# Will this change to a Trainium2 kernel pass its check?

The kernel runs 3 model parts in a row (persimmon, moonl, qwen317) on the 8 cores of one Trainium2 chip. It is written with Tile and Bass and kept as a source tree under src/, which a build step joins into one file. The check builds it, runs it in the instruction-level simulator with the race detector on, and compares the outputs with a reference. The source before the change passes.

## The change

~~~diff
--- a/src/persimmon/norm_in.py
+++ b/src/persimmon/norm_in.py
@@ -41,11 +41,12 @@
         for _ in range(n):
             last = job.pe.matmul(bank.f32, x[:, :128], x[:, :512], start=True, stop=True)
         self.warmed = job.P.tick(last)
-    def stats(self, t):
-        job, room, x = self.job, self.rooms.next(), getattr(self.job.mem, f"input{t}")
+    def stats(self, t, parts=range(4)):
+        job, x = self.job, getattr(self.job.mem, f"input{t}")
+        room = self.rooms.next() if parts.start == 0 else self.tile[t][1]
         job.touch(room.t, x)
         hold(job.dve, job.x_marks[t], room.free)
-        self.tile[t] = x, room, part_stats(job, [(i, x[:, 512 * i : 512 * i + 512]) for i in range(4)], room.t[:])
+        self.tile[t] = x, room, part_stats(job, [(i, x[:, 512 * i : 512 * i + 512]) for i in parts], room.t[:])
     def root(self, t):
         x, room, last = self.tile[t]
         self.job.touch(room.t)
--- a/src/persimmon/opening.py
+++ b/src/persimmon/opening.py
@@ -16,11 +16,12 @@
         plan.load_norm_columns(job, columns)
         tables.load_identity(job)
         plan.load_projections(job, 0)
-        tables.load(job)
+        plan.load_rows(job, self.rows)
         plan.load_tile(job, 1)
         plan.load_projections(job, 1)
+        tables.load(job)
         plan.load_tile(job, 2)
-        plan.load_rows(job, self.rows, self.angles)
+        plan.load_angles(job, self.angles)
         plan.load_own_rows(job, 0, batches[0])
         self.own = [[b.landed()] for b in batches]
         norms.constants(job)
@@ -36,21 +37,16 @@
         norm_in.columns(job, columns.landed())
         self.entry.norm(0)
         self.enter(0)
-        tables.cast_rest(job)
+        spread_rows(job, self.rows.landed(), self.angles.landed(), self.banks(2))
         measured = norm_in.measure_own(job, self.own[1])
-        self.entry.stats(1)
+        self.entry.stats(1, range(0, 2))
         normed = norm_in.norm_own(job, measured)
-        self.entry.root(1)
-        self.entry.norm(1)
-        self.entry.warm(m.banks[5], 7)
+        self.entry.stats(1, range(2, 4))
+        self.entry.warm(m.banks[5], 5)
         self.part(0, range(0, 8))
         job.touch(m.firstT1)
         marks, _ = norm_in.flip(job, m.normed1, norm_in.ROWS, m.firstT1, normed, m.banks[4:6])
         job.result([m.firstT1], marks)
-    def spread(self, vectors):
-        tables.vectors(self.job, vectors)
-        spread_rows(self.job, self.rows.landed(), self.angles.landed(), self.banks(2))
-        turn_tables(self.job)
     def arrange(self):
         marks = norm_in.arrange(self.job)
         plan.load_weights(self.job, marks[-2:])
@@ -73,20 +69,25 @@
         self.entry.flip(t, self.mem.banks[6:8])
     def projections(self, vectors):
         e = self.entry
+        turn_tables(self.job)
+        e.root(1)
+        tables.cast_rest(self.job)
+        self.part(0, range(8, 16))
+        e.norm(1)
+        self.enter(1)
+        tables.vectors(self.job, vectors)
         e.stats(2)
-        self.part(0, range(8, 16))
-        self.enter(1)
-        self.spread(vectors)
+        self.part(1, range(0, 8))
+        self.begin(0)
         e.root(2)
         e.norm(2)
-        self.begin(0)
-        self.part(1, range(0, 8))
+        self.part(1, range(8, 16))
         self.enter(2)
-        self.part(1, range(8, 16))
         self.measure(0)
         self.begin(1)
+        self.part(2, range(0, 8))
         self.finish(0)
-        self.part(2, range(0, 12))
+        self.part(2, range(8, 12))
         self.flip(0, 7)
         self.part(2, range(12, 16))
         self.arrange()
--- a/src/persimmon/plan.py
+++ b/src/persimmon/plan.py
@@ -90,15 +90,17 @@
     for j, n in enumerate("qkv"):
         w = job.ins[f"persimmon_w_{n}"].rearrange("(p k) c -> p k c", k=16)
         job.wqkv_marks[part].append(job.stream.load(m.wqkv[:, j, ks, :], w[:, ks, :]))
-def load_rows(job, batch, angles):
+def load_rows(job, batch):
     m, ins, at = job.mem, job.ins, 0
-    job.touch(m.small_rows, m.angles)
+    job.touch(m.small_rows)
     for n in ("b_q", "b_k", "b_v", "g_qn", "g_kn"):
         src = ins[f"persimmon_{n}"].rearrange("(o c) -> o c", o=1)
         batch.load(m.small_rows[:, at : at + src.shape[1]], src)
         at += src.shape[1]
+def load_angles(job, batch):
+    job.touch(job.mem.angles)
     for j, n in enumerate(("cos", "sin")):
-        angles.load(m.angles[:, j], ins[f"persimmon_{n}"].rearrange("(t p) c -> p t c", p=128))
+        batch.load(job.mem.angles[:, j], job.ins[f"persimmon_{n}"].rearrange("(t p) c -> p t c", p=128))
 def load_weights(job, after):
     m, ins, load = job.mem, job.ins, job.stream.load
     job.touch(m.wo, m.wup, m.wdn1)
--- a/src/persimmon/rotate.py
+++ b/src/persimmon/rotate.py
@@ -14,13 +14,12 @@
     hold(pe, job.ones_ready, landed, *(b.free for b in banks))
     pe.matmul(banks[0].f32, m.ones[:1, :], m.small_rows[:, :512], start=True, stop=True)
     full = job.P.tick(pe.matmul(banks[1].f32[:, :384], m.ones[:1, :], m.small_rows[:, 512:], start=True, stop=True))
-    hold(job.dve, full)
-    banks[0].free = job.V.tick(job.dve.tensor_copy(m.qkv_bias[:, :512], banks[0].f32))
     hold(job.act, full)
+    gains = m.head_gain[:].rearrange("p j e -> p (j e)")
+    job.act.activation(gains, banks[1].f32[:, 256:384], Act.Copy)
     job.act.activation(m.qkv_bias[:, 512:], banks[1].f32[:, :256], Act.Copy)
-    gains = m.head_gain[:].rearrange("p j e -> p (j e)")
-    banks[1].free = job.A.tick(job.act.activation(gains, banks[1].f32[:, 256:384], Act.Copy))
-    job.spread_marks = [banks[0].free, banks[1].free]
+    banks[0].free = banks[1].free = job.A.tick(job.act.activation(m.qkv_bias[:, :512], banks[0].f32, Act.Copy))
+    job.spread_marks = [banks[0].free]
     job.angles_landed = angles_landed
 def tables(job):
     m, pool, G = job.mem, job.pool, job.G
~~~

## Review

The diff moves calls between methods of src/persimmon/opening.py, splits stats of input tile 1 into two halves and moves the spread of rows ahead. What is the whole order of calls in opening.py before the change, and which marks and banks do the moved calls receive?

~~~text
$ cat -n src/persimmon/opening.py | sed -n '1,80p'
1	from src.common import norms, tables
2	from src.common.stream import Batch
3	from src.persimmon import norm_in, plan
4	from src.persimmon.qkv import project
5	from src.persimmon.rotate import Rotation, clear, ones, spread_rows
6	from src.persimmon.rotate import tables as turn_tables
7	class Opening:
8	    def __init__(self, job):
9	        m = self.mem = job.mem
10	        self.job, job.x_marks, job.wqkv_marks = job, [], [[], []]
11	        batches = [Batch(job, engine, f"own_rows{half}") for half, engine in enumerate((job.sp, job.act))]
12	        columns, self.rows, self.angles = (Batch(job, job.sp, f"{n}_landed") for n in ("columns", "rows", "angles"))
13	        job.act.preload_act_table_set("natural_log_exp_and_others")
14	        plan.load_own_rows(job, 1, batches[1])
15	        plan.load_tile(job, 0)
16	        plan.load_norm_columns(job, columns)
17	        tables.load_identity(job)
18	        plan.load_projections(job, 0)
19	        tables.load(job)
20	        plan.load_tile(job, 1)
21	        plan.load_projections(job, 1)
22	        plan.load_tile(job, 2)
23	        plan.load_rows(job, self.rows, self.angles)
24	        plan.load_own_rows(job, 0, batches[0])
25	        self.own = [[b.landed()] for b in batches]
26	        norms.constants(job)
27	        ones(job)
28	        job.v_marks, job.qkT_marks = [None] * 6, [None] * 6
29	        clear(job)
30	        self.entry, self.rotation, self.sets, self.full = norm_in.Entry(job), Rotation(job), {}, {}
31	        self.flipped = self.entry.flipped
32	        self.entry.warm(m.banks[7], 8)
33	        self.entry.stats(0)
34	        self.entry.root(0)
35	        tables.cast(job)
36	        norm_in.columns(job, columns.landed())
37	        self.entry.norm(0)
38	        self.enter(0)
39	        tables.cast_rest(job)
40	        measured = norm_in.measure_own(job, self.own[1])
41	        self.entry.stats(1)
42	        normed = norm_in.norm_own(job, measured)
43	        self.entry.root(1)
44	        self.entry.norm(1)
45	        self.entry.warm(m.banks[5], 7)
46	        self.part(0, range(0, 8))
47	        job.touch(m.firstT1)
48	        marks, _ = norm_in.flip(job, m.normed1, norm_in.ROWS, m.firstT1, normed, m.banks[4:6])
49	        job.result([m.firstT1], marks)
50	    def spread(self, vectors):
51	        tables.vectors(self.job, vectors)
52	        spread_rows(self.job, self.rows.landed(), self.angles.landed(), self.banks(2))
53	        turn_tables(self.job)
54	    def arrange(self):
55	        marks = norm_in.arrange(self.job)
56	        plan.load_weights(self.job, marks[-2:])
57	        self.flipped.update(dict.fromkeys(range(3, 6), marks))
58	    def banks(self, t):
59	        return (self.mem.banks[t], self.mem.banks[3 + t]) if t < 3 else (self.mem.banks[1], self.mem.banks[3])
60	    def part(self, t, blocks):
61	        self.full[t] = project(self.job, t, self.flipped[t], *self.banks(t), blocks)
62	    def quarter(self, t, i):
63	        self.part(t, range(4 * i, 4 * i + 4))
64	    def begin(self, t):
65	        self.sets[t] = self.rotation.begin(t, self.full[t], *self.banks(t))
66	    def measure(self, t):
67	        self.rotation.measure(self.sets[t])
68	    def finish(self, t):
69	        self.rotation.finish(self.sets[t])
70	    def flip(self, t, bank):
71	        self.rotation.flip(t, self.sets[t], self.mem.banks[bank])
72	    def enter(self, t):
73	        self.entry.flip(t, self.mem.banks[6:8])
74	    def projections(self, vectors):
75	        e = self.entry
76	        e.stats(2)
77	        self.part(0, range(8, 16))
78	        self.enter(1)
79	        self.spread(vectors)
80	        e.root(2)
~~~

Lines 58-59 give banks(2) as banks 2 and 5, and lines 45 and 48 use bank 5 for warm and banks 4:6 for flip; the changed spread_rows precedes both. Hazards from this: bank 5 reuse between spread and warm, room rotation with split stats, late tables. How do Entry, its rooms and warm in src/persimmon/norm_in.py wait?

~~~text
$ cat -n src/persimmon/norm_in.py | sed -n '1,80p'
1	from concourse import mybir
2	from src.common.flip import flip_rows
3	from src.common.norms import layer_stats, part_stats
4	from src.common.order import Ring, Slot, hold
5	from src.persimmon.config import BLOCKS, EPS
6	Op, Act = mybir.AluOpType, mybir.ActivationFunctionType
7	ROWS = 48
8	ON_ACT = (2, 5, 8, 11, 14)
9	def columns(job, landed):
10	    m = job.mem
11	    job.touch(m.norm_cols16, m.norm_cols)
12	    hold(job.dve, landed)
13	    job.norm_cols_ready = job.V.tick(job.dve.tensor_copy(m.norm_cols[:], m.norm_cols16[:]))
14	def measure_own(job, arrived):
15	    m, x = job.mem, job.mem.rows1[:ROWS, :]
16	    job.touch(m.rows1, m.room)
17	    hold(job.dve, *arrived)
18	    last = part_stats(job, [(i, x[:, 512 * i : 512 * i + 512]) for i in range(4)], m.room[:ROWS, :])
19	    return layer_stats(job, last, EPS, m.room[:ROWS, :])
20	def norm_own(job, measured):
21	    m, (mean, scale, ready) = job.mem, measured
22	    job.touch(m.rows1, m.normed1, m.room)
23	    hold(job.dve, ready)
24	    return job.V.tick(job.dve.tensor_scalar(m.normed1[:], m.rows1[:ROWS, :], mean, scale, Op.subtract, Op.mult))
25	def flip(job, src, rows, out, normed, banks, each=None):
26	    m = job.mem
27	    job.touch(src, m.norm_cols)
28	    hold(job.dve, job.norm_cols_ready)
29	    hold(job.act, job.norm_cols_ready)
30	    block = lambda k: src[:].rearrange("p (c k) -> p k c", k=BLOCKS)[:, k, :]
31	    gain, bias = m.norm_cols[:, 0, :], m.norm_cols[:, 1, :]
32	    return flip_rows(job, block, rows, BLOCKS, banks, out, gain, bias, (normed, job.tables_ready), room=m.first_room, each=each)
33	class Entry:
34	    def __init__(self, job):
35	        m = job.mem
36	        self.job, self.rooms, self.tile, self.flipped = job, Ring([Slot(m.room2), Slot(m.room_b)]), {}, {}
37	    def warm(self, bank, n):
38	        job, x = self.job, self.job.mem.input0
39	        job.touch(x, bank.pair)
40	        hold(job.pe, job.x_marks[0])
41	        for _ in range(n):
42	            last = job.pe.matmul(bank.f32, x[:, :128], x[:, :512], start=True, stop=True)
43	        self.warmed = job.P.tick(last)
44	    def stats(self, t):
45	        job, room, x = self.job, self.rooms.next(), getattr(self.job.mem, f"input{t}")
46	        job.touch(room.t, x)
47	        hold(job.dve, job.x_marks[t], room.free)
48	        self.tile[t] = x, room, part_stats(job, [(i, x[:, 512 * i : 512 * i + 512]) for i in range(4)], room.t[:])
49	    def root(self, t):
50	        x, room, last = self.tile[t]
51	        self.job.touch(room.t)
52	        self.tile[t] = x, room, layer_stats(self.job, last, EPS, room.t[:])
53	    def norm(self, t):
54	        job, dve = self.job, self.job.dve
55	        x, room, (mean, scale, ready) = self.tile[t]
56	        job.touch(x, room.t)
57	        hold(dve, ready, self.warmed)
58	        room.free = job.V.tick(dve.tensor_scalar(x[:], x[:], mean, scale, Op.subtract, Op.mult))
59	    def flip(self, t, banks):
60	        job, (x, room, _) = self.job, self.tile[t]
61	        job.touch(job.mem.hT)
62	        out = job.mem.hT[:, :, 128 * t : 128 * t + 128]
63	        self.flipped[t] = []
64	        flip(job, x, 128, out, room.free, banks, self.flipped[t])
65	def arrange(job):
66	    m, marks = job.mem, []
67	    src = m.first1
68	    job.touch(m.hT)
69	    for k in range(BLOCKS):
70	        dst = m.hT[:, k, 384:].rearrange("p (t r i) -> p r t i", t=3, r=8)
71	        part = src[:, :, k, :].rearrange("p r (t i) -> p r t i", i=16)
72	        if k in ON_ACT:
73	            marks.append(job.A.tick(job.act.activation(dst, part, Act.Copy)))
74	        else:
75	            marks.append(job.V.tick(job.dve.tensor_copy(dst, part)))
76	    job.result([src], [marks[-1], marks[-2]])
77	    return marks
~~~

The read showed rooms alternating room2 and room_b, and that warm (lines 37-43) holds only x_marks[0] and touches bank.pair, not bank.free. Hazards: warm on bank 5 may overwrite what spread_rows still reads; cast_rest and tables.load move later; the split room. What does spread_rows in src/persimmon/rotate.py hold, who reads bank 5, and who consumes spread_marks?

~~~text
$ cat -n src/persimmon/rotate.py | sed -n '1,80p'
1	from concourse import mybir
2	from src.common.norms import inverse_root
3	from src.common.order import Ring, hold
4	from src.persimmon.config import EPS, HEAD, SCALE, TILES, TURN
5	Op, Act = mybir.AluOpType, mybir.ActivationFunctionType
6	AX = mybir.AxisListType
7	PARTS = ((slice(0, TURN), slice(TURN, 2 * TURN), -1.0), (slice(TURN, 2 * TURN), slice(0, TURN), 1.0))
8	def ones(job):
9	    job.touch(job.mem.ones)
10	    job.ones_ready = job.V.tick(job.dve.memset(job.mem.ones[:], 1.0))
11	def spread_rows(job, landed, angles_landed, banks):
12	    m, pe = job.mem, job.pe
13	    job.touch(m.ones, m.small_rows, m.qkv_bias, m.head_gain, *(b.pair for b in banks))
14	    hold(pe, job.ones_ready, landed, *(b.free for b in banks))
15	    pe.matmul(banks[0].f32, m.ones[:1, :], m.small_rows[:, :512], start=True, stop=True)
16	    full = job.P.tick(pe.matmul(banks[1].f32[:, :384], m.ones[:1, :], m.small_rows[:, 512:], start=True, stop=True))
17	    hold(job.dve, full)
18	    banks[0].free = job.V.tick(job.dve.tensor_copy(m.qkv_bias[:, :512], banks[0].f32))
19	    hold(job.act, full)
20	    job.act.activation(m.qkv_bias[:, 512:], banks[1].f32[:, :256], Act.Copy)
21	    gains = m.head_gain[:].rearrange("p j e -> p (j e)")
22	    banks[1].free = job.A.tick(job.act.activation(gains, banks[1].f32[:, 256:384], Act.Copy))
23	    job.spread_marks = [banks[0].free, banks[1].free]
24	    job.angles_landed = angles_landed
25	def tables(job):
26	    m, pool, G = job.mem, job.pool, job.G
27	    job.touch(m.turn_a, m.turn_b, m.angles, m.head_gain)
28	    hold(pool, *job.spread_marks, job.angles_landed)
29	    cos, sin = m.angles[:, 0], m.angles[:, 1]
30	    for j, scale in ((0, SCALE), (1, 1.0)):
31	        every = lambda cut: m.head_gain[:, j, cut].unsqueeze(1).broadcast_to([128, TILES, cut.stop - cut.start])
32	        rest = slice(2 * TURN, HEAD)
33	        for to, other, sign in PARTS:
34	            pool.tensor_tensor(m.turn_a[:, :, j, to], cos, every(to), Op.mult)
35	            last = G.tick(pool.tensor_tensor(m.turn_b[:, :, j, to], sin, every(other), Op.mult))
36	            hold(pool, last)
37	            last = G.tick(pool.tensor_scalar(m.turn_b[:, :, j, to], m.turn_b[:, :, j, to], sign * scale, None, Op.mult))
38	        last = G.tick(pool.tensor_copy(m.turn_a[:, :, j, rest], every(rest)))
39	        if scale != 1.0:
40	            hold(pool, last)
41	            last = G.tick(pool.tensor_scalar(m.turn_a[:, :, j, :], m.turn_a[:, :, j, :], scale, None, Op.mult))
42	    job.turn_ready = last
43	def clear(job):
44	    m = job.mem
45	    job.touch(m.qz)
46	    for half in range(2):
47	        other = slice(64 - 64 * half, 128 - 64 * half)
48	        job.q_cleared = job.G.tick(job.pool.memset(m.qz[other, half::2, :], 0.0))
49	        hold(job.pool, job.q_cleared)
50	class Scratch:
51	    def __init__(self, m, i):
52	        self.qk, self.turned, self.squares = (getattr(m, f"{n}{i}") for n in ("qk", "turned", "squares"))
53	        self.crossed, self.qkr, self.sums = (getattr(m, f"{n}{i}") for n in ("crossed", "qkr", "qk_sums"))
54	        self.squared = self.reduced = self.summed = self.flipped = self.ready = None
55	class Rotation:
56	    def __init__(self, job):
57	        self.job, self.sets = job, Ring([Scratch(job.mem, i) for i in range(2)])
58	    def begin(self, t, full, qk_bank, v_bank):
59	        job, m, s = self.job, self.job.mem, self.sets.next()
60	        dve, act, pool = job.dve, job.act, job.pool
61	        job.touch(m.qkv_bias, m.v, m.turn_a, m.turn_b, qk_bank.pair, v_bank.pair)
62	        job.touch(s.qk, s.turned, s.squares, s.crossed)
63	        hold(dve, full, s.squared, s.summed, *job.spread_marks)
64	        flat = s.qk[:].rearrange("p h e -> p (h e)")
65	        qk = qk_bank.free = job.V.tick(dve.tensor_tensor(flat, qk_bank.f32, m.qkv_bias[:, :512], Op.add))
66	        hold(act, qk, s.reduced)
67	        s.squared = job.A.tick(act.activation(s.squares[:], s.qk[:], Act.Square))
68	        v_bank.free = job.V.tick(dve.tensor_tensor(m.v[:, t, :], v_bank.f32[:, :256], m.qkv_bias[:, 512:], Op.add))
69	        job.v_marks[t] = v_bank.free
70	        four = lambda ap: ap.rearrange("p (j h) e -> p j h e", j=2)
71	        spread = lambda ap: ap.unsqueeze(2).broadcast_to([128, 2, 4, ap.shape[-1]])
72	        hold(pool, qk, job.turn_ready, s.ready)
73	        turned = job.G.tick(pool.tensor_tensor(four(s.turned[:]), four(s.qk[:]), spread(m.turn_a[:, t]), Op.mult))
74	        for to, other, _ in PARTS:
75	            crossed = four(s.crossed[:, :, to])
76	            last = job.G.tick(pool.tensor_tensor(crossed, four(s.qk[:, :, other]), spread(m.turn_b[:, t, :, to]), Op.mult))
77	        hold(pool, turned, last)
78	        both = s.turned[:, :, : 2 * TURN]
79	        s.summed = job.G.tick(pool.tensor_tensor(both, both, s.crossed[:], Op.add))
80	        return s
~~~

In the diff spread_rows ends with two ACT copies of bank 5 and one of bank 2, and the mark of the last one goes into free of both banks, which warm never reads; in the listing, begin (line 63) and tables (line 28) consume spread_marks. The imports name src.common.order as the source of hold. What do hold, Slot and Ring do, and does anything there add an order on its own?

~~~text
$ cat -n src/common/order.py | sed -n '1,80p'
1	from typing import NamedTuple
2	class Mark(NamedTuple):
3	    sem: object
4	    n: int
5	class Clock:
6	    def __init__(self, tc, name):
7	        self.sem, self.n = tc.alloc_semaphore(name), 0
8	    def tick(self, inst):
9	        inst.then_inc(self.sem, 1)
10	        self.n += 1
11	        return Mark(self.sem, self.n)
12	    def last(self):
13	        return Mark(self.sem, self.n)
14	class Known:
15	    counts = {}
16	    @classmethod
17	    def nothing(cls):
18	        cls.counts = {}
19	def hold(engine, *marks):
20	    latest = {}
21	    for m in marks:
22	        if m is not None and m.n > Known.counts.get((id(engine), id(m.sem)), 0):
23	            if id(m.sem) not in latest or m.n > latest[id(m.sem)].n:
24	                latest[id(m.sem)] = m
25	    for key, m in latest.items():
26	        Known.counts[id(engine), key] = m.n
27	        engine.wait_ge(m.sem, m.n)
28	class Ring:
29	    def __init__(self, items):
30	        self.items, self.k = list(items), 0
31	    def next(self):
32	        self.k += 1
33	        return self.items[(self.k - 1) % len(self.items)]
34	class Slot:
35	    def __init__(self, t):
36	        self.t, self.free = t, None
~~~

The file shows hold as an explicit wait that is skipped when the engine already waited for that count; nothing there adds orders by itself. The name touch in warm and spread_rows is not defined there. Where in src are touch, the result method, bank.free, pair and the f32 view defined or set, so that implied orders on bank 5 can be judged?

~~~text
$ grep -rnE 'def touch|def result|\.pair\b|\.free = |\.free\b|self\.f32|class Bank|def clock|Known|critical|tile_critical|def load\b' src
src/qwen317/project.py:8:    job.touch(m.h3T, m.wq3, m.wkv3, m.qk3, m.v3, m.turned3, m.crossed3, m.junk3, m.qkr3, m.stats3, m.turn3, bank.pair)
src/qwen317/project.py:9:    hold(pe, job.h3_ready, bank.free, *job.wqkv3_marks)
src/qwen317/project.py:21:    bank.free = V.tick(dve.scalar_tensor_tensor(q, out[:, HEAD:256], m.stats3[:, 14:15], q, Op.mult, Op.add))
src/qwen317/project.py:22:    hold(act, bank.free)
src/qwen317/project.py:27:    hold(dve, bank.free, job.turn3_ready)
src/qwen317/enter.py:15:    job.touch(m.x3T, m.h3T, m.squares3, m.twice3, m.width_gain3, bank.pair)
src/qwen317/enter.py:16:    hold(pe, job.turn3_ready, bank.free)
src/qwen317/enter.py:24:    bank.free = V.tick(dve.tensor_copy(flat[:RUN, :], bank.f32[:RUN, :]))
src/qwen317/enter.py:25:    hold(dve, bank.free)
src/qwen317/enter.py:35:    job.touch(m.squares3, m.ones3, m.stats3, m.pick, bank.pair)
src/qwen317/enter.py:36:    hold(pe, job.squares3_ready, job.turn3_ready, bank.free)
src/qwen317/enter.py:40:    bank.free = scaled = inverse_root(job, s(1), bank.f32[:ROWS, 0:1], 1.0 / WIDTH, EPS, job.P.tick(last))
src/qwen317/finish.py:27:    job.touch(m.table16, *(b.pair for b in used))
src/qwen317/finish.py:29:        hold(pe, bank.free)
src/qwen317/finish.py:38:    job.touch(m.table16, m.y2, *(b.pair for b in used))
src/qwen317/finish.py:44:            bank.free = job.A.tick(job.act.activation(m.y2[:, cut], out, Act.Copy))
src/qwen317/finish.py:47:            bank.free = job.V.tick(job.dve.tensor_copy(m.y2[:, cut], out))
src/qwen317/finish.py:48:        marks.append(bank.free)
src/qwen317/prepare.py:7:    job.touch(m.kcache, m.table16, bank.pair)
src/qwen317/prepare.py:8:    hold(pe, bank.free, job.kcache_marks[pair // 2])
src/qwen317/prepare.py:15:        job.touch(m.kcache, bank.pair)
src/qwen317/prepare.py:18:            bank.free = job.A.tick(job.act.activation(dst, bank.b16, mybir.ActivationFunctionType.Copy))
src/qwen317/prepare.py:20:            bank.free = job.V.tick(job.dve.tensor_copy(dst, bank.b16))
src/qwen317/prepare.py:21:        job.key_marks[pair] = bank.free
src/qwen317/attend.py:13:    job.touch(m.qkr3, m.spread_q, m.junk3, m.stats3, m.table16, flip_bank.pair)
src/qwen317/attend.py:14:    hold(pe, job.qk3_ready, flip_bank.free)
src/qwen317/attend.py:17:    flip_bank.free = job.spread3_ready = job.V.tick(spread(job, m.spread_q[:], flip_bank.b16[:, :ROWS]))
src/qwen317/attend.py:24:    job.touch(m.spread_q, m.kcache, bank.pair)
src/qwen317/attend.py:25:    hold(pe, job.spread3_ready, bank.free, *job.key_marks)
src/qwen317/attend.py:38:    bank.free = job.A.tick(act.activation(m.p3[:], bank.f32[:ROWS, :], Act.Exp, bias=s(8), accum_out=s(9)))
src/qwen317/attend.py:55:    job.touch(m.p3, m.pT3, m.table16, flip_bank.pair)
src/qwen317/attend.py:56:    hold(pe, divided, flip_bank.free)
src/qwen317/attend.py:61:    flip_bank.free = job.pT3_ready = V.tick(dve.tensor_copy(m.pT3[:], flip_bank.b16[:, : ROWS * PAST_BLOCKS]))
src/qwen317/attend.py:64:    job.touch(m.pT3, m.new3, m.vcache, m.v3, bank.pair)
src/qwen317/attend.py:65:    hold(pe, job.pT3_ready, job.new3_ready, bank.free, *job.vcache_marks)
src/qwen317/attend.py:74:    bank.free = finish.heads(job, out)
src/qwen317/attend.py:75:    return bank.free
src/moonl/tail.py:14:    bank.free = job.V.tick(dve.tensor_tensor(out[:].rearrange("p k i -> p (k i)"), src, res, Op.add))
src/moonl/tail.py:15:    job.result([out, *received], [bank.free, full])
src/moonl/tail.py:27:            job.touch(slot.t, out, m.table16, *(b.pair for b in banks))
(194 lines in all)
~~~

The 39 printed lines of 194 did not show touch, result or the bank definition; they did show other writers holding bank.free before PE writes. The names still need their definition for bank 5 and for the DMA reorder. Where are touch, result, Bank, part_stats, layer_stats, flip_rows, project, cast_rest, vectors and tables.load defined?

~~~text
$ grep -rnE '(def (touch|result|part_stats|layer_stats|flip_rows|project|cast|cast_rest|vectors|load|load_identity|landed|alloc\w*|stats|projections)\(|class (Bank|Job|Stream|Batch|Memory|Mem)|\btouch =|[bB]anks = |\.spread\(|projections\()' src
src/handover.py:77:        projection.banks, projection.swap_banks = m.ring(0, 1, 7), m.ring(4)
src/qwen317/project.py:6:def project(job, bank):
src/moonl/mlp.py:9:        self.job, self.banks = job, m.ring(0, 1, 2, 3)
src/moonl/mlp.py:18:            slot, fulls, banks = self.silus.next(), [], [self.banks.next() for _ in range(2)]
src/moonl/project.py:34:        self.job, self.banks, self.swap_banks = job, m.ring(0, 1, 2, 3), m.ring(4, 5)
src/moonl/plan.py:75:def load_projections(job, after):
src/moonl/attention.py:8:    score_banks = 2, 0, 1
src/schedule.py:18:        moonl_plan.load_projections(job, [mark])
src/common/flip.py:4:def flip_rows(job, block, rows, blocks, banks, out, gain, bias=None, wait=(), keep=slice(None), room=None, each=None):
src/common/arena.py:7:class Bank:
src/common/arena.py:18:        self.banks = [Bank(self.pairs[i // 2], i % 2) for i in range(8)]
src/common/stream.py:2:class Stream:
src/common/stream.py:6:    def load(self, dst, src, after=()):
src/common/stream.py:14:class Batch:
src/common/stream.py:17:    def load(self, dst, src):
src/common/stream.py:20:    def landed(self):
src/common/tables.py:10:def load(job):
src/common/tables.py:20:def load_identity(job):
src/common/tables.py:24:def cast(job):
src/common/tables.py:31:def cast_rest(job):
src/common/tables.py:41:def vectors(job, names):
src/common/job.py:6:class Job:
src/common/job.py:36:    def touch(self, *tensors):
src/common/job.py:41:    def result(self, tensors, marks):
src/common/attend.py:26:        self.score_pairs, self.score_banks = Ring([m.banks[0:2], m.banks[2:4]]), m.ring(*view.score_banks)
src/common/attend.py:28:        self.out_banks, self.late_banks = m.ring(7), m.ring(7, 0, 1, 2, 3)
src/common/attend.py:29:        self.third_banks = m.ring(3)
src/common/attend.py:62:        u.banks = self.score_pairs.next() if u.keys > 512 else [self.score_banks.next()]
src/common/norms.py:17:def part_stats(job, parts, room):
src/common/norms.py:21:def layer_stats(job, last, eps, room, first=0):
src/persimmon/norm_in.py:44:    def stats(self, t):
src/persimmon/opening.py:18:        plan.load_projections(job, 0)
src/persimmon/opening.py:21:        plan.load_projections(job, 1)
src/persimmon/opening.py:74:    def projections(self, vectors):
src/persimmon/opening.py:79:        self.spread(vectors)
src/persimmon/mlp.py:9:        self.job, self.banks = job, m.ring(0, 1, 2, 3)
src/persimmon/mlp.py:45:        banks = [self.take(group) for _ in which]
src/persimmon/plan.py:87:def load_projections(job, part):
src/persimmon/attention.py:6:    score_banks = 0, 2
src/persimmon/program.py:17:        first.projections(vectors)
(42 lines in all)
~~~

The grep located touch at src/common/job.py:36, result at 41, Bank at src/common/arena.py:7, tables at src/common/tables.py:10-41 and flip_rows at src/common/flip.py:4. Does touch emit a wait or an instruction on PE that could order the warm matmuls of bank 5 after the ACT copies of spread_rows?

~~~text
$ cat -n src/common/job.py | sed -n '1,60p'
1	from contextlib import contextmanager
2	from src.common.arena import Arena
3	from src.common.exchange import Exchange
4	from src.common.order import Clock, Known, hold
5	from src.common.stream import Stream
6	class Job:
7	    def __init__(self, tc, ins, outs):
8	        Known.nothing()
9	        self.tc, self.nc, self.ins, self.outs = tc, tc.nc, ins, outs
10	        nc = tc.nc
11	        self.pe, self.dve, self.act, self.pool, self.sp = nc.tensor, nc.vector, nc.scalar, nc.gpsimd, nc.sync
12	        self.P, self.V, self.A, self.G = (Clock(tc, f"{n}_count") for n in ("pe", "dve", "act", "pool"))
13	        self.mem = Arena(nc)
14	        self.early, self.late = tc.alloc_semaphore("section_open"), tc.alloc_semaphore("section_result")
15	        self.stream = Stream(self, depth=12)
16	        self.exchange = Exchange(self)
17	        self.rank_on_act, self._rank = self.act.partition_id(), None
18	        self.done, self.results, self.sends = None, [], 0
19	    @property
20	    def rank(self):
21	        if self._rank is None:
22	            self._rank = self.sp.partition_id()
23	        return self._rank
24	    @contextmanager
25	    def section(self):
26	        self.done, self.results = {(self.early, 1): [], (self.late, 1): []}, []
27	        with self.tc.tile_critical(done=self.done):
28	            self.pe.nop().then_inc(self.early, 1)
29	            yield
30	            hold(self.pool, *self.results)
31	            self.pool.nop().then_inc(self.late, 1)
32	        self.done = None
33	    def send_rows(self):
34	        self.sends = self.sends % 3 + 1
35	        return getattr(self.mem, f"send{self.sends - 1}")
36	    def touch(self, *tensors):
37	        listed = self.done[self.early, 1]
38	        for t in tensors:
39	            if all(t.name != x.name for x in listed):
40	                listed.append(t[:])
41	    def result(self, tensors, marks):
42	        self.done[self.late, 1] += [t[:] for t in tensors]
43	        self.results += marks
~~~

The grep pointed to the table loads and casts at src/common/tables.py:10-41; of these the change moves load behind load_projections(1), and cast_rest into projections, behind the flip of normed1 and still in front of vectors. Which marks and engines do load, cast, cast_rest and vectors use, and does any consumer that the change puts earlier depend on cast_rest?

~~~text
$ cat -n src/common/tables.py | sed -n '1,60p'
1	import numpy as np
2	from src.common.arena import BF16, F32
3	from src.common.order import hold
4	from src.common.stream import Batch
5	P = 128
6	OUT_OF_SIGHT = -1e30
7	SEL = 80
8	SWAP = 2 * P + 2 * SEL + 16
9	OWN = SWAP + P
10	def load(job):
11	    table = np.zeros((P, OWN + 48), np.float32)
12	    table[:, P : 2 * P] = np.where(np.arange(P)[:, None] >= np.arange(P)[None, :], 0.0, OUT_OF_SIGHT)
13	    table[np.arange(P), 2 * P + SEL + np.arange(P) % 16] = 1.0
14	    table[np.arange(P), SWAP + (np.arange(P) ^ 32)] = 1.0
15	    table[:48, OWN:], table[48, OWN:] = np.eye(48), 1.0
16	    source = job.nc.inline_tensor(table[:, P:], name="tables")
17	    batch = Batch(job, job.sp, "tables_landed")
18	    batch.load(job.mem.table32[:, P:], source[:, :])
19	    job.table_landed = batch.landed()
20	def load_identity(job):
21	    batch = Batch(job, job.sp, "identity_landed")
22	    batch.load(job.mem.table32[:, :P], job.nc.inline_tensor(np.eye(P, dtype=np.float32), name="identity")[:, :])
23	    job.identity_landed = batch.landed()
24	def cast(job):
25	    m = job.mem
26	    job.touch(m.table32, m.table16)
27	    hold(job.dve, job.identity_landed)
28	    job.tables_ready = job.V.tick(job.dve.tensor_copy(m.table16[:, :P], m.table32[:, :P]))
29	    job.ident = m.table16[:, :P]
30	    job.causal = m.table16[:, P : 2 * P]
31	def cast_rest(job):
32	    hold(job.dve, job.table_landed)
33	    job.tables_ready = job.V.tick(job.dve.tensor_copy(job.mem.table16[:, P:], job.mem.table32[:, P:]))
34	def adder(job, tile, rows):
35	    start = 2 * P + SEL - 16 * tile
36	    return job.mem.table16[:, start : start + rows]
37	def own(job, rows):
38	    return job.mem.table16[:49, OWN : OWN + rows]
39	def swap(job):
40	    return job.mem.table16[:, SWAP : SWAP + P]
41	def vectors(job, names):
42	    m, at, first = job.mem, 0, {}
43	    job.touch(m.vec_rows)
44	    batch = Batch(job, job.sp, "vectors_landed")
45	    for name in names:
46	        src = job.ins[name]
47	        n = src.shape[0] // P
48	        batch.load(m.vec_rows[at : at + n, :], src.rearrange("(n p) -> n p", p=P))
49	        first[name], at = at, at + n
50	    job.vec_first, job.vec_count, job.vec_landed = first, at, batch.landed()
51	def columns(job, bank):
52	    m, n = job.mem, job.vec_count
53	    job.touch(m.vec_rows, m.vec_cols, bank.pair)
54	    hold(job.pe, job.tables_ready, job.vec_landed, bank.free)
55	    flipped = job.P.tick(job.pe.transpose(bank.b16[:, :n], m.vec_rows[:n, :], job.ident[:n, :n]))
56	    hold(job.dve, flipped)
57	    bank.free = job.cols_ready = job.V.tick(job.dve.tensor_copy(m.vec_cols[:, :n], bank.b16[:, :n]))
58	def column(job, name, k):
59	    at = job.vec_first[name] + k
60	    return job.mem.vec_cols[:, at : at + 1]
~~~

Job.touch only lists tensors for the section's entry and emits no PE wait; cast covers the identity columns and cast_rest the others. Next from the diff are flips run before cast_rest. What does flip_rows in src/common/flip.py read from the tables, and where does PE wait on ACT or bank.free around the bank-5 flip after warm?

~~~text
$ cat -n src/common/flip.py | sed -n '1,50p'
1	from concourse import mybir
2	from src.common.order import hold
3	Op, Act = mybir.AluOpType, mybir.ActivationFunctionType
4	def flip_rows(job, block, rows, blocks, banks, out, gain, bias=None, wait=(), keep=slice(None), room=None, each=None):
5	    pe, act, dve, marks = job.pe, job.act, job.dve, []
6	    first = blocks // 3 if each is None else blocks // 2
7	    runs = lambda ap: ap.rearrange("p k (j i) -> p k j i", i=16)
8	    one = lambda columns, k: columns[:, k : k + 1]
9	    job.touch(job.mem.table16)
10	    hold(pe, *wait)
11	    for which, bank in enumerate(banks):
12	        ks = range(first, blocks) if which else range(first)
13	        job.touch(bank.pair)
14	        hold(pe, bank.free)
15	        for at, k in enumerate(ks):
16	            last = pe.transpose(bank.b16[:, rows * at : rows * at + rows], block(k), job.ident[:rows, :rows])
17	        full = job.P.tick(last)
18	        hold(dve if which else act, full)
19	        src = runs(bank.b16[:, : rows * len(ks)].rearrange("p (k r) -> p k r", r=rows))[:, :, keep]
20	        dst = runs(out[:, ks.start : ks.stop, :])
21	        if which and each is None:
22	            spread = lambda columns: columns[:, first:].unsqueeze(2).unsqueeze(3).broadcast_to([128, *dst.shape[1:]])
23	            if bias is None:
24	                bank.free = job.V.tick(dve.tensor_tensor(dst, src, spread(gain), Op.mult))
25	            else:
26	                job.touch(room)
27	                scaled = runs(room[:, : len(ks), : dst.shape[2] * 16])
28	                bank.free = job.V.tick(dve.tensor_tensor(scaled, src, spread(gain), Op.mult))
29	                hold(dve, bank.free)
30	                marks.append(job.V.tick(dve.tensor_tensor(dst, scaled, spread(bias), Op.add)))
31	                continue
32	        else:
33	            for at, k in enumerate(ks):
34	                if which:
35	                    last = dve.tensor_scalar(dst[:, at], src[:, at], one(gain, k), one(bias, k), Op.mult, Op.add)
36	                else:
37	                    shift = 0.0 if bias is None else one(bias, k)
38	                    last = act.activation(dst[:, at], src[:, at], Act.Identity, bias=shift, scale=one(gain, k))
39	                if each is not None or at == len(ks) - 1:
40	                    bank.free = (job.V if which else job.A).tick(last)
41	                if each is not None:
42	                    each.append(bank.free)
43	        marks.append(bank.free)
44	    return marks, full
~~~

The Bank class was located at src/common/arena.py:7 and the bank list at line 18, and warm writes bank.f32 whole. What region does the f32 view of bank 5 cover, does it include columns 0 to 383 that ACT reads in spread_rows, and where are room_b, small_rows and table32 placed?

~~~text
$ cat -n src/common/arena.py | sed -n '1,60p'
1	from concourse import mybir
2	from src.common.order import Ring
3	F32, BF16 = mybir.dt.float32, mybir.dt.bfloat16
4	SIZE = {F32: 4, BF16: 2}
5	BASE = 16512
6	BYTES = 212736
7	class Bank:
8	    def __init__(self, pair, half):
9	        self.pair = pair
10	        self.f32 = pair[:, 512 * half : 512 * half + 512]
11	        self.b16 = self.f32.bitcast(BF16)
12	        self.free = None
13	class Arena:
14	    def __init__(self, nc):
15	        self.nc, self.placed, self.mem = nc, [], {}
16	        self.slab = nc.alloc_sbuf_tensor("slab", [128, BYTES], mybir.dt.uint8)
17	        self.pairs = [nc.alloc_psum_tensor(f"pair{i}", [128, 1024], F32) for i in range(4)]
18	        self.banks = [Bank(self.pairs[i // 2], i % 2) for i in range(8)]
19	    def place(self, name, shape, dtype, at, phases):
20	        size = SIZE[dtype]
21	        for n in shape[1:]:
22	            size *= n
23	        assert at % 32 == 0 and at + size <= BYTES, (name, at, size)
24	        for other, lo, hi, first, last in self.placed:
25	            apart = at >= hi or lo >= at + size or phases[0] > last or first > phases[1]
26	            assert apart, f"{name} at {at}+{size} meets {other} at {lo}..{hi}"
27	        self.placed.append((name, at, at + size, *phases))
28	        self.mem[name] = self.nc.alloc_sbuf_tensor_at(name, list(shape), dtype, offset=BASE + at)
29	        return self.mem[name]
30	    def __getattr__(self, name):
31	        return self.__dict__["mem"][name]
32	    def numbered(self, name, numbers):
33	        return [self.mem[f"{name}{i}"] for i in numbers]
34	    def ring(self, *numbers):
35	        return Ring(self.banks[i] for i in numbers)
~~~

The grep pointed to part_stats and layer_stats at src/common/norms.py:17-21; the diff splits part_stats of tile 1 over two calls with norm_own between. Which engine do they run on, which room columns do parts 2 and 3 write, and do they wait on PE or put a PE wait into the stream before warm?

~~~text
$ cat -n src/common/norms.py | sed -n '1,50p'
1	from concourse import mybir
2	from src.common.order import hold
3	Act = mybir.ActivationFunctionType
4	EPS = {1e-5: 0, 1e-6: 1}
5	def constants(job):
6	    job.touch(job.mem.eps)
7	    for eps, at in EPS.items():
8	        job.eps_ready = job.V.tick(job.dve.memset(job.mem.eps[:, at : at + 1], eps))
9	def inverse_root(job, out, src, scale, eps, ready, first=0):
10	    act, A = job.act, job.A
11	    job.touch(job.mem.eps)
12	    hold(act, ready, job.eps_ready)
13	    bias = job.mem.eps[first : first + out.shape[0], EPS[eps] : EPS[eps] + 1]
14	    last = A.tick(act.activation(out, src, Act.Ln, bias=bias, scale=scale))
15	    hold(act, last)
16	    return A.tick(act.activation(out, out, Act.Exp, scale=-0.5))
17	def part_stats(job, parts, room):
18	    for i, part in parts:
19	        last = job.V.tick(job.dve.bn_stats(room[:, 6 * i : 6 * i + 6], part))
20	    return last
21	def layer_stats(job, last, eps, room, first=0):
22	    dve, V = job.dve, job.V
23	    hold(dve, last)
24	    last = V.tick(dve.bn_aggr(room[:, 24:26], room[:, :24]))
25	    return room[:, 24:25], room[:, 26:27], inverse_root(job, room[:, 26:27], room[:, 25:26], 1.0, eps, last, first)
~~~

Bank 5's f32 is one 512-column half of its pair, so it includes columns 0 to 383; stats write room columns 6i to 6i+5 on DVE and add no PE wait, so nothing printed orders warm after ACT. Remaining is a block on the reordered loads: what does src/common/stream.py make the issuing engine wait for, and how does landed count?

~~~text
$ cat -n src/common/stream.py | sed -n '1,40p'
1	from src.common.order import Mark, hold
2	class Stream:
3	    def __init__(self, job, depth):
4	        self.job, self.depth, self.count = job, depth, 0
5	        self.sems = [job.tc.alloc_semaphore(f"load{i}") for i in range(depth)]
6	    def load(self, dst, src, after=()):
7	        sp, lap, sem = self.job.sp, self.count // self.depth, self.sems[self.count % self.depth]
8	        if lap:
9	            sp.wait_ge(sem, 16 * lap)
10	        hold(sp, *after)
11	        sp.dma_start(dst, src).then_inc(sem, 16)
12	        self.count += 1
13	        return Mark(sem, 16 * lap + 16)
14	class Batch:
15	    def __init__(self, job, engine, name):
16	        self.engine, self.sem, self.count = engine, job.tc.alloc_semaphore(name), 0
17	    def load(self, dst, src):
18	        self.engine.dma_start(dst, src).then_inc(self.sem, 16)
19	        self.count += 1
20	    def landed(self):
21	        return Mark(self.sem, 16 * self.count)
~~~

stream.py shows that Stream.load waits on SP for an earlier load of the same semaphore (line 9) and for the after marks (line 10), while the moved loads of tables and rows, like the load of angles, are Batch loads, issued without a wait (line 18), and each Batch counts on its own semaphore. The warm matmuls on bank 5 remain without a wait for ACT's reads. Does the check report that race?

## Verdict

1. The change puts spread_rows before warm on bank 5. banks(2) is banks 2 and 5 (opening.py:58-59).
2. In spread_rows, PE writes bank 5 and ticks full (rotate.py:16). ACT waits for full, then reads bank 5 columns 256-383 and 0-255 in the changed code. The read completes with the mark in bank.free.
3. warm then writes the whole f32 half of bank 5 (norm_in.py:42; arena.py:10). Its wait is for x_marks[0] alone (line 40); bank.free is not held. touch lists tensors for the section (job.py:36-40) and emits no wait. The stats and own-row calls between them show no PE wait (norms.py:17-25, norm_in.py:14-24).
4. Before the change, warm preceded spread, so spread_rows' hold on b.free and PE order covered bank 5. Now PE can overwrite it while ACT reads: this fires.
5. The split stats keeps one room; parts 2 and 3 write columns 12-23 and root(1) waits for the last DVE tick (norms.py:19, 23): closed.
6. The early flips read job.ident, cast from the identity load (tables.py:24-29, flip.py:16): closed for cast_rest. Batches have their own semaphores (stream.py:16).
7. Open: project, the rest of plan.py and the SBUF placements were not read; a deadlock or overlap there is judged less likely than step 4.

Forecast: data race.

## The check

~~~text
tile_stack_persimmon_moonl_qwen317.py: 44 modules, 2400 lines
E   concourse.bass_interp.WorkerRaceCondition: Worker process crashed during simulation: 1 (exit code 1), 2 (exit code 1), 3 (exit code 1), 4 (exit code 1), 5 (exit code 1), 6 (exit code 1), 7 (exit code 1), 8 (exit code 1)
E   Worker 1 raised bass_rust.PsumBankConflict: PSUM bank conflict (core 0): Activation READ(pair2) and the earlier PE WRITE(pair2) both use PSUM bank 5, partitions 0-31, and nothing orders them: the earlier instruction is PE instruction #31 and engine Activation is only synchronized with PE instructions through #26. Two engines may not access one 2048-byte PSUM bank within the same 32-partition quadrant at the same time, reads included and whether or not their bytes overlap (here partitions 0-127 on PE and 0-127 on Activation): the bank is one single-ported RAM per partition and the hardware does not arbitrate. On trn2 the NEFF runs to completion and NRT reports TRAINIUM_NC_ERROR_TYPE_PSUM_COLLISION (NRT_EXEC_COMPLETED_WITH_ERR, code 1004), a colliding read can return corrupted data and a colliding Activation or DVE write is mostly dropped; measured for every pairing of a PE write, an Activation read or write and a DVE read or write in one block, clean across quadrants and across banks. Order the two with a semaphore wait, or put them on different banks. (neuron-cc's scheduler fence
E   Prior Instruction I-426 :  PE Matmult out=[dt.float32@pair2_set+512:[[1024, 128], [1, 512]]] in=[dt.bfloat16@timed_kernel/input0_96_set:[[2048, 128], [1, 512]], dt.bfloat16@timed_kernel/input0_96_set:[[2048, 128], [1, 128]]] start_tensor_calc=True stop_tensor_calc=True tile_size=(128, 128) tile_position=(0, 0)  update:S[pe_count]++1 layer=timed_kernel
E   Current Instruction I-401 : ACT Activation wait:S[pe_count]>=4 out=[dt.float32@timed_kernel/head_gain_134_set:[[128, 128], [1, 128]]] in=[dt.float32@pair2_set+768:[[1024, 128], [1, 128]], 0, 1, 0] func=ActivationFunctionType.Copy  layer=timed_kernel
E   Prior WRITE AP: PhysicalAccessPattern(ap=[[1024, 128], [1, 512]], offset=512, dtype=dt.float32, dynamic_ap_info=None, memref='pair2', memsetref='pair2_set', shape_register=None, bass_ap=None)
E   Current READ AP: PhysicalAccessPattern(ap=[[1024, 128], [1, 128]], offset=768, dtype=dt.float32, dynamic_ap_info=None, memref='pair2', memsetref='pair2_set', shape_register=None, bass_ap=None)
E   Prior Instruction Traceback:
E     File "test_sim_stack_persimmon_moonl_qwen317.py", line 1161, in test_tile_stack_persimmon_moonl_qwen317
E       _rtest()
E     File "test_sim_stack_persimmon_moonl_qwen317.py", line 867, in test_tile_stack_persimmon_moonl_qwen317
E       _ret = tile_stack_persimmon_moonl_qwen317_kernel(tc, ins, outs)
E     File "src/main.py:9, in tile_stack_persimmon_moonl_qwen317_kernel
E       schedule__run(common_job__Job(tc, ins, outs))
E     File "src/schedule.py:23, in schedule__run
E       opened = persimmon_program__opening(job, schedule__VECTORS)
E     File "src/persimmon/program.py:14, in persimmon_program__opening
E       first = persimmon_opening__Opening(job)
E     File "src/persimmon/opening.py:45, in __init__
E       self.entry.warm(m.banks[5], 5)
E     File "src/persimmon/norm_in.py:42, in warm
E       last = job.pe.matmul(bank.f32, x[:, :128], x[:, :512], start=True, stop=True)
E   Current Instruction Traceback:
E     File "test_sim_stack_persimmon_moonl_qwen317.py", line 1161, in test_tile_stack_persimmon_moonl_qwen317
E       _rtest()
E     File "test_sim_stack_persimmon_moonl_qwen317.py", line 867, in test_tile_stack_persimmon_moonl_qwen317
E       _ret = tile_stack_persimmon_moonl_qwen317_kernel(tc, ins, outs)
E     File "src/main.py:9, in tile_stack_persimmon_moonl_qwen317_kernel
E       schedule__run(common_job__Job(tc, ins, outs))
E     File "src/schedule.py:23, in schedule__run
E       opened = persimmon_program__opening(job, schedule__VECTORS)
E     File "src/persimmon/program.py:14, in persimmon_program__opening
E       first = persimmon_opening__Opening(job)
E     File "src/persimmon/opening.py:40, in __init__
E       persimmon_rotate__spread_rows(job, self.rows.landed(), self.angles.landed(), self.banks(2))
E     File "src/persimmon/rotate.py:19, in persimmon_rotate__spread_rows
E       job.act.activation(gains, banks[1].f32[:, 256:384], persimmon_rotate__Act.Copy)
E   (The other workers' errors are in this exception's `raised`, and on stderr.)
1 failed
~~~

## Finding the cause

The check answered with a race on bank 5: the ACT read in spread_rows (rotate.py:19) against PE #31, the warm matmul of opening.py:45. A bank that no other engine may still be using at that point would need no wait. What runs before and around the opening in src/persimmon/program.py, and does it use bank 4?

~~~text
$ cat -n src/persimmon/program.py | sed -n '1,40p'
1	from src.common.attend import advance, finish
2	from src.common.warm import keep
3	from src.persimmon import attention, middle, mlp, tail
4	from src.persimmon.opening import Opening
5	def opening(job, vectors):
6	    m, x, waiting = job.mem, job.exchange, []
7	    def step():
8	        done = next(steps)
9	        if done:
10	            job.result([done[1]], done[2])
11	            waiting.append(done[:2])
12	    with x.block([m.first1[:]], sends=1):
13	        with job.section():
14	            first = Opening(job)
15	        x.gather(m.first1[:], m.firstT1[:])
16	    with job.section():
17	        first.projections(vectors)
18	        steps = attention.begin(job).tiles(range(6), job.send_rows)
19	        advance(steps, 2)
20	        for t in (3, 4, 5):
21	            for i in range(4):
22	                first.quarter(t, i)
23	                step()
24	                if i == 0:
25	                    first.flip(t - 2, 7)
26	                    first.measure(t - 1)
27	                if i == 1:
28	                    first.finish(t - 1)
29	            first.begin(t)
30	        step()
31	        keep(job, job.mem.banks[5], 3)
32	        first.flip(4, 7)
33	        first.measure(5)
34	        step()
35	        keep(job, job.mem.banks[4], 3)
36	        step()
37	        keep(job, job.mem.banks[5], 3)
38	        first.finish(5)
39	        step()
40	        keep(job, job.mem.banks[4], 3)
~~~

The traceback printed schedule.py:23 as the line that calls the opening, so anything issued before it could also use a bank. Which calls stand ahead of line 23 in src/schedule.py, and do they put work on PE or read PSUM?

~~~text
$ cat -n src/schedule.py | sed -n '1,40p'
1	from src import ending, handover
2	from src.moonl import plan as moonl_plan
3	from src.moonl import program as moonl_program
4	from src.persimmon import plan as persimmon_plan
5	from src.persimmon import program as persimmon_program
6	from src.qwen317 import plan as qwen317_plan
7	VECTORS = persimmon_plan.VECTORS + moonl_plan.VECTORS
8	def run(job):
9	    persimmon_plan.place(job.mem)
10	    moonl_plan.place(job.mem)
11	    qwen317_plan.place(job.mem)
12	    m = job.mem
13	    buffers = [m.gathered0, m.gathered1, m.gathered2, m.tokens0, m.tokens1, m.latent0, m.latent1, m.partials3]
14	    buffers += m.numbered("recv", range(6)) + m.numbered("page", range(6)) + m.numbered("leaf", range(4))
15	    buffers += m.numbered("group", range(3))
16	    def begun(mark):
17	        persimmon_plan.load_down_rest(job, [mark])
18	        moonl_plan.load_projections(job, [mark])
19	    def raised(mark):
20	        moonl_plan.load_gate_up(job, [mark])
21	        moonl_plan.load_attention(job, [mark])
22	    with job.tc.manual_schedule():
23	        opened = persimmon_program.opening(job, VECTORS)
24	        with job.exchange.block([t[:] for t in buffers], sends=42):
25	            persimmon_program.attention_and_up(job, *opened, begun, raised)
26	            steps = handover.down_and_entry(job)
27	            moonl_program.attention_and_middle(job, steps)
28	            ending.run(job)
~~~

The traceback names opening.py:45 as the warm on bank 5, and part(0) runs directly after it through project. Which lines of src/persimmon/qkv.py set up the matmuls, the banks and their waits, so that a warm on another bank can be judged against them?

~~~text
$ grep -rnE . src/persimmon/qkv.py
1:from src.common.order import hold
2:from src.persimmon.config import BLOCKS, COLS
3:def project(job, t, flipped, qk_bank, v_bank, blocks=range(BLOCKS)):
4:    m, pe = job.mem, job.pe
5:    job.touch(m.hT, m.wqkv, qk_bank.pair, v_bank.pair)
6:    if blocks.start == 0:
7:        hold(pe, qk_bank.free, v_bank.free)
8:    for k in blocks:
9:        hold(pe, flipped[k])
10:        if k % 8 == 0:
11:            hold(pe, *job.wqkv_marks[k // 8])
12:        rows, first, last = m.hT[:, k, 128 * t : 128 * t + 128], k == 0, k == BLOCKS - 1
13:        pe.matmul(qk_bank.f32, rows, m.wqkv[:, 0:2, k, :], start=first, stop=last)
14:        end = pe.matmul(v_bank.f32[:, :COLS], rows, m.wqkv[:, 2, k, :], start=first, stop=last)
15:    return job.P.tick(end)
~~~

The conflict lies on bank 5 while warm receives its bank as an argument. Which lines under src/persimmon call warm or use banks by number, and is bank 4 read by any engine between the first flip and the flip of normed1?

~~~text
$ grep -rnE 'warm\(|banks\[|warmed|spread_rows\(|m\.ring\(' src/persimmon
src/persimmon/norm_in.py:37:    def warm(self, bank, n):
src/persimmon/norm_in.py:43:        self.warmed = job.P.tick(last)
src/persimmon/norm_in.py:58:        hold(dve, ready, self.warmed)
src/persimmon/opening.py:33:        self.entry.warm(m.banks[7], 8)
src/persimmon/opening.py:40:        spread_rows(job, self.rows.landed(), self.angles.landed(), self.banks(2))
src/persimmon/opening.py:45:        self.entry.warm(m.banks[5], 5)
src/persimmon/opening.py:48:        marks, _ = norm_in.flip(job, m.normed1, norm_in.ROWS, m.firstT1, normed, m.banks[4:6])
src/persimmon/opening.py:55:        return (self.mem.banks[t], self.mem.banks[3 + t]) if t < 3 else (self.mem.banks[1], self.mem.banks[3])
src/persimmon/opening.py:67:        self.rotation.flip(t, self.sets[t], self.mem.banks[bank])
src/persimmon/opening.py:69:        self.entry.flip(t, self.mem.banks[6:8])
src/persimmon/opening.py:97:        tables.columns(self.job, self.mem.banks[6])
src/persimmon/mlp.py:9:        self.job, self.banks = job, m.ring(0, 1, 2, 3)
src/persimmon/program.py:31:        keep(job, job.mem.banks[5], 3)
src/persimmon/program.py:35:        keep(job, job.mem.banks[4], 3)
src/persimmon/program.py:37:        keep(job, job.mem.banks[5], 3)
src/persimmon/program.py:40:        keep(job, job.mem.banks[4], 3)
src/persimmon/program.py:58:            summed = middle.sum_columns(job, group, [m.banks[5]])
src/persimmon/program.py:60:            totalled = middle.mean(job, group, summed, m.banks[4])
src/persimmon/program.py:64:            rooted = middle.root(job, group, centered, m.banks[4])
src/persimmon/program.py:77:        summed = middle.sum_columns(job, 2, m.banks[6:8])
src/persimmon/program.py:79:        centered = middle.center(job, 2, middle.mean(job, 2, summed, m.banks[4]))
src/persimmon/program.py:81:        normed = middle.norm(job, 2, middle.root(job, 2, centered, m.banks[5]))
src/persimmon/program.py:87:        keep(job, m.banks[7], 8)
src/persimmon/rotate.py:11:def spread_rows(job, landed, angles_landed, banks):
src/persimmon/rotate.py:15:    pe.matmul(banks[0].f32, m.ones[:1, :], m.small_rows[:, :512], start=True, stop=True)
src/persimmon/rotate.py:16:    full = job.P.tick(pe.matmul(banks[1].f32[:, :384], m.ones[:1, :], m.small_rows[:, 512:], start=True, stop=True))
src/persimmon/rotate.py:19:    job.act.activation(gains, banks[1].f32[:, 256:384], Act.Copy)
src/persimmon/rotate.py:20:    job.act.activation(m.qkv_bias[:, 512:], banks[1].f32[:, :256], Act.Copy)
src/persimmon/rotate.py:21:    banks[0].free = banks[1].free = job.A.tick(job.act.activation(m.qkv_bias[:, :512], banks[0].f32, Act.Copy))
src/persimmon/rotate.py:22:    job.spread_marks = [banks[0].free]
~~~

The lists show no reader of bank 4 ahead of the flip of normed1 in the opening. A second point: cast_rest touches nothing and now lies in the second section. Where is table32 placed, and in which phases, relative to other tensors, and who else touches it?

~~~text
$ grep -rnE 'table32|small_rows|"angles"|room_b|room2\b' src
src/common/tables.py:18:    batch.load(job.mem.table32[:, P:], source[:, :])
src/common/tables.py:22:    batch.load(job.mem.table32[:, :P], job.nc.inline_tensor(np.eye(P, dtype=np.float32), name="identity")[:, :])
src/common/tables.py:26:    job.touch(m.table32, m.table16)
src/common/tables.py:28:    job.tables_ready = job.V.tick(job.dve.tensor_copy(m.table16[:, :P], m.table32[:, :P]))
src/common/tables.py:33:    job.tables_ready = job.V.tick(job.dve.tensor_copy(job.mem.table16[:, P:], job.mem.table32[:, P:]))
src/persimmon/norm_in.py:36:        self.job, self.rooms, self.tile, self.flipped = job, Ring([Slot(m.room2), Slot(m.room_b)]), {}, {}
src/persimmon/opening.py:12:        columns, self.rows, self.angles = (Batch(job, job.sp, f"{n}_landed") for n in ("columns", "rows", "angles"))
src/persimmon/plan.py:40:    put("angles", (128, 2, 6, 16), BF16, 177792, (0, 0))
src/persimmon/plan.py:42:    put("small_rows", (1, 896), BF16, 184256, (0, 0))
src/persimmon/plan.py:46:    put("room_b", (128, 32), F32, 180416, (0, 0))
src/persimmon/plan.py:49:    put("table32", (128, 608), F32, 181248, (0, 0))
src/persimmon/plan.py:76:    put("room2", (128, 32), F32, 210656, (0, 11))
src/persimmon/plan.py:95:    job.touch(m.small_rows)
src/persimmon/plan.py:98:        batch.load(m.small_rows[:, at : at + src.shape[1]], src)
src/persimmon/rotate.py:13:    job.touch(m.ones, m.small_rows, m.qkv_bias, m.head_gain, *(b.pair for b in banks))
src/persimmon/rotate.py:15:    pe.matmul(banks[0].f32, m.ones[:1, :], m.small_rows[:, :512], start=True, stop=True)
src/persimmon/rotate.py:16:    full = job.P.tick(pe.matmul(banks[1].f32[:, :384], m.ones[:1, :], m.small_rows[:, 512:], start=True, stop=True))
~~~

Section hands tile_critical a done dictionary of the touched tensors, and the second section would read table32 without listing it. Which lines in the library define tile_critical and explain what an unlisted tensor means?

~~~text
$ grep -rnE 'def tile_critical|tile_critical\(|done=' lib/concourse/tile.py
(nothing)
~~~

The placements put table32 at 181248 with 128x608 F32 in phase 0, away from room_b and small_rows; the grep on tile.py matched nothing. The listing rule stays open. Which files under lib/concourse name tile_critical and its done argument?

~~~text
$ grep -rnE tile_critical lib/concourse
(library or docs, not printed)
~~~

The grep pointed to the definition of tile_critical at lib/concourse/tile_rust.pyi:849. What does its text there say of the done argument and of tensors which a body uses but does not list, as table32 would be in the second section?

~~~text
$ cat -n lib/concourse/tile_rust.pyi | sed -n '849,928p'
(library or docs, not printed)
~~~

The lines read at tile_rust.pyi:849-855 give the signature of tile_critical and do not show what an unlisted tensor means, so table32 in the second section stays open; this build accepted it. The conflict itself is on bank 5. Does moving the warm matmuls to bank 4, which spread_rows does not use, cure the race and let the run finish?

The message names PSUM bank 5: the ACT copy into head_gain at rotate.py:19 waits for pe_count 4 (the tick at rotate.py:16), while PE instruction #31, a warm matmul (norm_in.py:42, called at opening.py:45), writes the same bank. warm waits for x_marks[0] alone and ignores bank.free, so PE goes on to it while ACT may still be reading. The change moved spread_rows to opening.py:40, ahead of the warm on bank 5; before, it ran in the later section, after that warm. Bank 4 is the other bank of the flip at opening.py:48. spread_rows uses banks 2 and 5, part(0) uses 0 and 3, and enter uses 6 and 7, so ACT reads bank 4 only after the flip's own PE tick.

~~~diff
--- a/src/persimmon/opening.py
+++ b/src/persimmon/opening.py
@@ -42,7 +42,7 @@
         self.entry.stats(1, range(0, 2))
         normed = norm_in.norm_own(job, measured)
         self.entry.stats(1, range(2, 4))
-        self.entry.warm(m.banks[5], 5)
+        self.entry.warm(m.banks[4], 5)
         self.part(0, range(0, 8))
         job.touch(m.firstT1)
         marks, _ = norm_in.flip(job, m.normed1, norm_in.ROWS, m.firstT1, normed, m.banks[4:6])
~~~

The check likely passes: warm then writes a bank with no reader in flight, the flip of normed1 follows on PE, and its bank-5 half holds the ACT mark of spread_rows. The remaining doubt is cast_rest reading table32 in the second section.

~~~text
tile_stack_persimmon_moonl_qwen317.py: 44 modules, 2400 lines
Relative error of output 0 in the simulator: 3.547e-03
Relative error of output 1 in the simulator: 4.986e-03
Relative error of output 2 in the simulator: 5.137e-03
1 passed
~~~

## Why

The change moved spread_rows in src/persimmon/opening.py ahead of the warm matmuls on PSUM bank 5. spread_rows writes that bank on PE, and ACT then copies it into head_gain and qkv_bias. ACT waits for PE's tick (pe_count 4 in the message), but Entry.warm in src/persimmon/norm_in.py holds x_marks[0] and not bank.free, so nothing made PE wait for those copies before warm. The check reported a PsumBankConflict: ACT's read at rotate.py:19 against PE's write at norm_in.py:42. Moving warm to bank 4, with no other edit, passed, which bears out the shared bank; a hold on bank.free in warm was not run.

To carry away: here Entry.warm, which does not hold bank.free, failed on a bank with earlier ACT reads that PE had not waited for, and held on banks with no earlier reads.

Read before the verdict: src/persimmon/opening.py:1-80, src/persimmon/norm_in.py:1-80, src/persimmon/rotate.py:1-80, src/common/order.py:1-80, src/common/job.py:1-60, src/common/tables.py:1-60, src/common/flip.py:1-50, src/common/arena.py:1-60, src/common/norms.py:1-50, src/common/stream.py:1-40.
